# Will this change to a Trainium2 kernel pass its check?

The kernel runs 3 model parts in a row (gemma1b, dsv2, olmo1) on the 8 cores of one Trainium2 chip. It is written with Tile and Bass and kept as a source tree under src/, which a build step joins into one file. The check builds it, runs it in the instruction-level simulator with the race detector on, and compares the outputs with a reference. The source before the change passes.

## The change

~~~diff
--- a/src/olmo1/plan.py
+++ b/src/olmo1/plan.py
@@ -3,9 +3,9 @@
     row = k.sb.row
     row("B", 0, ("o_kT", [128, 96, 128], BF), ("o_w", [128, 3, 16, 256], BF))
     row("C", 0, ("o_keys", [128, 2, 32, 128], BF))
-    at = row("C", 0, ("o_v0", [128, 64, 128], BF), ("y1T", [128, 8, 2, 48], BF), ("o_c", [128, 16, 48], BF), ("o_sq", [128, 16, 48], BF),
-             ("o_mix", [128, 8, 2, 48], BF))
+    at = row("C", 0, ("o_v0", [128, 64, 128], BF), ("o_c", [128, 16, 48], BF), ("o_sq", [128, 16, 48], BF), ("o_mix", [128, 8, 2, 48], BF))
     assert at <= 22656
+    row("A", 44160, ("y1T", [128, 8, 2, 48], BF))
     row("D", 36864, ("o_v1", [128, 16, 128], BF))
     at = row("D", 46272, ("o_v2", [128, 16, 128], BF), ("o_wo", [128, 16, 256], BF))
     assert at == 58560
--- a/src/olmo1/project.py
+++ b/src/olmo1/project.py
@@ -11,7 +11,7 @@
     k.pool.wait(k.pool.last)
     k.m["ones_f"] = k.pool.done(k.nc.gpsimd.memset(sb.tiny("ones_f", [128, 1], F32)[:], 1.0))
 def send(k):
-    k.m["y1T"] = k.exchange.gather(k.sb["y1T"][:], k.sb["y1b"][:, :, 0:48], "R p m t -> S p R m t", after=[k.m["y1b", 0, 1], k.m["xg", 1]])
+    k.m["y1T"] = k.exchange.gather(k.sb["y1T"][:], k.sb["y1b"][:, :, 0:48], "R p m t -> S p R m t", after=[k.m["y1b", 0, 1]])
 def center(k, bank):
     sb, y = k.sb, k.sb["y1T"][:].rearrange("p r m t -> p (r m) t")
     mean, t = column_sums(k, bank, [y[:, j, :] for j in range(16)], sb["over2048"][:], [k.m["y1T"], k.m["over2048"]])
~~~

## Review

The diff moves y1T from row C to row A at offset 44160 and drops the wait on k.m["xg", 1] from the gather in send. Which tiles sit in each row of src/olmo1/plan.py, and how are the rows declared there?

~~~text
$ cat -n src/olmo1/plan.py | sed -n '1,60p'
1	from src.common.kit import BF, F32
2	def place(k):
3	    row = k.sb.row
4	    row("B", 0, ("o_kT", [128, 96, 128], BF), ("o_w", [128, 3, 16, 256], BF))
5	    row("C", 0, ("o_keys", [128, 2, 32, 128], BF))
6	    at = row("C", 0, ("o_v0", [128, 64, 128], BF), ("y1T", [128, 8, 2, 48], BF), ("o_c", [128, 16, 48], BF), ("o_sq", [128, 16, 48], BF),
7	             ("o_mix", [128, 8, 2, 48], BF))
8	    assert at <= 22656
9	    row("D", 36864, ("o_v1", [128, 16, 128], BF))
10	    at = row("D", 46272, ("o_v2", [128, 16, 128], BF), ("o_wo", [128, 16, 256], BF))
11	    assert at == 58560
12	    at = row("D", 40960, ("o_e", [96, 128], F32), ("o_p", [96, 128], BF), ("o_pT", [128, 96], BF), ("o_qk", [128, 4, 48], BF),
13	             ("o_vT", [128, 96], F32), ("o_q", [128, 96], BF), ("o_qxk", [128, 96], F32))
14	    assert at <= 43712
15	    row("D", 25600, ("o_cg", [128, 16, 48], BF))
16	    row("D", 31232, ("o_s", [128, 96], F32))
~~~

The rows are named regions with byte offsets; y1T holds 8*2*48 BF elements per partition and stood after o_v0 in row C, line 6. The diff now puts it at 44160 of row A, which plan.py of olmo1 does not otherwise use. This grep follows the row A from the diff: which tiles does the source place in region A, and at which offsets?

~~~text
$ grep -rnE '"A"|y1T|"xg"' src
src/olmo1/project.py:14:    k.m["y1T"] = k.exchange.gather(k.sb["y1T"][:], k.sb["y1b"][:, :, 0:48], "R p m t -> S p R m t", after=[k.m["y1b", 0, 1], k.m["xg", 1]])
src/olmo1/project.py:16:    sb, y = k.sb, k.sb["y1T"][:].rearrange("p r m t -> p (r m) t")
src/olmo1/project.py:17:    mean, t = column_sums(k, bank, [y[:, j, :] for j in range(16)], sb["over2048"][:], [k.m["y1T"], k.m["over2048"]])
src/olmo1/project.py:18:    k.dve.wait(k.m["y1T"], t)
src/olmo1/plan.py:6:    at = row("C", 0, ("o_v0", [128, 64, 128], BF), ("y1T", [128, 8, 2, 48], BF), ("o_c", [128, 16, 48], BF), ("o_sq", [128, 16, 48], BF),
src/gemma1b/plan.py:6:    row("A", 0, ("x_tok", [128, 3, 1152], BF), ("xT", [128, 9, 384], BF), ("w_k", [128, 9, 256], BF), ("w_v", [128, 9, 256], BF),
src/phases/dsv2.py:29:        inputs.load_down(k, range(6), k.m["xg", 0])
src/common/arena.py:3:ZONES = {"CONST": (0, 8192), "A": (8192, 46080), "B": (54272, 49152), "C": (103424, 47232), "D": (150656, 62176)}
src/dsv2/mlp.py:6:    k.pe.wait(k.m["d_pad"], k.m[w], k.m["xg", h], k.banks.free[bank])
src/dsv2/plan.py:9:    row("A", 0, ("d_gate", [128, 16 * FF + PAD], BF), ("d_up", [128, 16 * FF + PAD], BF))
src/dsv2/out.py:35:    k.m["xg", g] = k.exchange.gather(sb[f"xg{g}"].bitcast(I32)[:], sb["xg_src"].bitcast(I32)[:, g, :], "R p c -> S p R c", after=[a, k.m["xg_src", g], *before])
src/dsv2/out.py:39:    k.dve.wait(k.m["xg", g])
~~~

The grep listed lines naming row A: gemma1b/plan.py line 6 and dsv2/plan.py line 9, where the row of d_gate and d_up of 16*FF+PAD elements starts at 0; arena.py line 3 gives A 46080 bytes. What else does dsv2/plan.py from that hit place, and where do FF and PAD come from?

~~~text
$ cat -n src/dsv2/plan.py | sed -n '1,50p'
1	from src.common.kit import BF, F32
2	from src.dsv2.config import FF, GROUPS, PAD
3	def place(k):
4	    row = k.sb.row
5	    row("C", 0, ("d_wq", [128, 9, 384], BF), ("d_wkv", [128, 9, 192], BF), ("d_lift", [128, 4, 512], BF), ("d_wo", [128, 16, 256], BF),
6	        ("d_down", [128, 6, 2048], BF))
7	    at = row("C", 24704, ("d_wq_raw", [128, 16, 384], BF), ("d_wkv_raw", [128, 16, 192], BF))
8	    assert at <= k.sb.at["d_down"] + 5 * 4096
9	    row("A", 0, ("d_gate", [128, 16 * FF + PAD], BF), ("d_up", [128, 16 * FF + PAD], BF))
10	    at = row("D", 43712, *((f"yr{h}", [128, 8, 11, 16], BF) for h in (0, 1)),
11	             *((f"kvT{h}", [128, 512], BF) for h in (0, 1)), *((f"kv_src{h}", [128, 64], BF) for h in (0, 1)),
12	             *((f"k_raw{h}", [128, 128], BF) for h in (0, 1)))
13	    at = row("D", at, ("qn", [128, 2, 256], BF), ("q_raw", [128, 256], BF), ("q_rot", [128, 256], BF), ("d_t1", [128, 128], F32),
14	        ("d_t2", [128, 128], F32), ("d_cosT", [128, 256], BF), ("d_sinT", [128, 256], BF), ("d_mix_src", [128, 2, 128], BF),
15	        ("k_rot", [128, 256], BF), ("kn", [128, 2, 256], BF), ("fold", [128, 384], F32))
16	    assert k.sb.at["fold"] == 58304 and at <= 60096
17	    row("D", 56768, ("fold2", [128, 384], F32))
18	    row("D", 60096, ("x2", [128, 2, 256], F32))
19	    row("D", 0, ("lat_sq0", [128, 4, 128], BF), ("lat_r0", [128, 128], F32), ("d_prob0", [128, 2, 128], F32), ("d_probn0", [128, 2, 128], BF),
20	        ("d_probT0", [128, 2, 128], BF), ("d_v", [128, 2, 256], BF), ("d_mix0", [128, 8, 2, 128], BF))
21	    row("D", 8704, ("lat_sq1", [128, 4, 128], BF), ("lat_r1", [128, 128], F32), ("d_probn1", [128, 2, 256], BF), ("d_probT1", [128, 2, 256], BF))
22	    row("D", 13312, ("d_mix1", [128, 8, 2, 128], BF))
23	    row("D", 17408, ("xg1", [128, 8, 258], BF), ("d_prob1", [128, 2, 256], F32))
24	    row("D", 27136, ("xg0", [128, 8, 258], BF), ("xg_src", [128, 2, 258], BF))
25	    row("D", 12288, ("x2_sq", [128, 2, 256], BF))
26	    row("D", 0, ("r2", [128, 256], F32), ("d_a", [128, 6, 128], BF))
27	    row("D", 3584, ("y1_tok", [128, 2, 256], BF), *((f"d_hid{g}", [128, 6, n], BF) for g, (_, n) in enumerate(GROUPS)), ("y1b", [128, 2, 256], BF))
28	    row("D", 8704, *((f"d_y_src{g}", [128, 8, 2, n], BF) for g, (_, n) in enumerate(GROUPS)))
29	    for g, place_ in enumerate((58560, 43712, 32768)):
30	        row("D", place_, (f"d_y_dst{g}", [128, 8, 2, GROUPS[g][1]], BF))
~~~

The arena.py hit showed that zone A is 46080 bytes, and the dsv2/plan.py hit that its tiles depend on FF and PAD. This grep follows those two names, and d_gate, d_up and d_pad: what are their values, and who writes and reads the two tiles?

~~~text
$ grep -rnE '\bFF\b|\bPAD\b|d_gate|d_up|d_pad' src
src/gemma1b/config.py:1:TOKENS, D, HEAD, FF = 384, 1152, 256, 864
src/gemma1b/config.py:7:HIDDEN = [(128 * j, min(128, FF - 128 * j)) for j in range(7)]
src/gemma1b/config.py:8:PAD = 128 * 7 - FF
src/gemma1b/config.py:9:PARTS = ((0, 512), (512, FF))
src/gemma1b/inputs.py:5:from src.gemma1b.config import FF, GROUPS, HIDDEN, KT, PAD, PARTS, WINDOW
src/gemma1b/inputs.py:38:def load_up(k, name, part, k0, k1, after=()):
src/gemma1b/inputs.py:40:    out = k.sb[name][:, FF * k0 : FF * k1].rearrange("p (k c) -> p k c", c=FF)[:, :, c0:c1]
src/gemma1b/inputs.py:50:        k.m["pad"] = k.pool.done(k.nc.gpsimd.memset(k.sb[name][:, KT * FF : KT * FF + PAD], 0.0))
src/gemma1b/mlp.py:3:from src.gemma1b.config import EACH, FF, HIDDEN, KT
src/gemma1b/mlp.py:9:            t = mm(k, k.banks.acc(bank, 128, 128), sb[w][:, FF * kt + h0 : FF * kt + h0 + 128], sb[f"hT{g}"][:, :, kt, :],
src/gemma1b/mlp.py:22:            t = mm(k, k.banks.acc(bank, 128, 128), sb[w][:, FF * kt + h0 : FF * kt + h0 + 128], sb[f"hT{g}"][:, :, kt, :],
src/gemma1b/plan.py:2:from src.gemma1b.config import EACH, FF, GROUPS, KT, OWN, PAD
src/gemma1b/plan.py:9:    row("B", 0, ("w_gate", [128, KT * FF + PAD], BF), ("w_up", [128, KT * FF + PAD], BF), ("w_down", [128, 7, 1152], BF))
src/phases/mlp.py:7:    inputs.load_up(k, "w_up", 1, 0, 9, k.m["hT", 0])
src/phases/attention.py:30:        inputs.load_up(k, "w_gate", 0, k0, k0 + 3)
src/phases/attention.py:33:        inputs.load_up(k, "w_up", 0, k0, k0 + 3)
src/phases/attention.py:124:    inputs.load_up(k, "w_up", 0, 6, 9, k.m["w parts", 0].ready)
src/phases/attention.py:125:    inputs.load_up(k, "w_gate", 1, 0, 9)
src/phases/dsv2.py:20:        inputs.load_up(k, "gate", 0, [k.m["y", 0].ready, k.m["x1", 2], k.m["y_attn", 1]])
src/phases/dsv2.py:21:        inputs.load_up(k, "gate", 4, k.m["y", 1].ready)
src/phases/dsv2.py:22:        inputs.load_up(k, "gate", 8, k.m["yr", 1].ready)
src/phases/dsv2.py:26:            inputs.load_up(k, name, k0)
src/phases/dsv2.py:27:        inputs.load_up(k, "up", 12, k.m["d_mix", 0])
src/dsv2/config.py:1:TOKENS, D, FF = 256, 2048, 684
src/dsv2/config.py:5:HIDDEN = [(128 * j, min(128, FF - 128 * j)) for j in range(6)]
src/dsv2/config.py:6:PAD = 128 * 6 - FF
src/dsv2/inputs.py:5:from src.dsv2.config import FF, HIDDEN, PAD
src/dsv2/inputs.py:18:def load_up(k, name, k0, after=()):
src/dsv2/inputs.py:20:    out = k.sb[f"d_{name}"][:, FF * k0 : FF * k1].rearrange("p (k c) -> p k c", c=FF)
src/dsv2/inputs.py:24:    for name in ("d_gate", "d_up"):
src/dsv2/inputs.py:25:        k.m["d_pad"] = k.pool.done(k.nc.gpsimd.memset(k.sb[name][:, 16 * FF : 16 * FF + PAD], 0.0))
src/dsv2/mlp.py:3:from src.dsv2.config import FF, GROUPS, HIDDEN, half
src/dsv2/mlp.py:6:    k.pe.wait(k.m["d_pad"], k.m[w], k.m["xg", h], k.banks.free[bank])
src/dsv2/mlp.py:8:        t = mm(k, k.banks.acc(bank, 128, n), k.sb[w][:, FF * kt + h0 : FF * kt + h0 + 128], k.sb[f"xg{h}"][:, kt // 2, 128 * (kt % 2) + c0 : 128 * (kt % 2) + c0 + n],
src/dsv2/mlp.py:21:    for w, bank, out in (("d_gate", banks[0], _a(k, g)), ("d_up", banks[1], sb[f"d_hid{g}"])):
src/dsv2/plan.py:2:from src.dsv2.config import FF, GROUPS, PAD
src/dsv2/plan.py:9:    row("A", 0, ("d_gate", [128, 16 * FF + PAD], BF), ("d_up", [128, 16 * FF + PAD], BF))
~~~

Values: FF 684 and PAD 84 in dsv2, so d_gate and d_up are 2*(16*684+84)*2 = 44112 bytes from 0, below 44160 if no padding is added; y1T would end at 45696, below 46080. Hazards: shared bytes in A, shifted o_c, o_sq, o_mix in C over d_wo, and the lost order after xg. How does row in arena.py, from the zone hit, align and check tiles?

~~~text
$ cat -n src/common/arena.py | sed -n '1,60p'
1	from concourse import mybir
2	BASE = 16512
3	ZONES = {"CONST": (0, 8192), "A": (8192, 46080), "B": (54272, 49152), "C": (103424, 47232), "D": (150656, 62176)}
4	SIZE = {mybir.dt.bfloat16: 2, mybir.dt.float32: 4}
5	class Arena:
6	    def __init__(self, nc):
7	        self.nc, self.tensors, self.tiny_at = nc, {}, ZONES["CONST"][0]
8	        self.at = {}
9	        self.used = set()
10	        nc.alloc_sbuf_tensor("arena", [128, sum(size for _, size in ZONES.values()) // 2], mybir.dt.bfloat16)
11	    def put(self, name, shape, dtype, zone, at):
12	        size = SIZE[dtype]
13	        for n in shape[1:]:
14	            size *= n
15	        start, room = ZONES[zone]
16	        assert at % 32 == 0 and at + size <= room, (name, zone, at, size, room)
17	        self.at[name] = at
18	        self.tensors[name] = self.nc.alloc_sbuf_tensor_at(name, list(shape), dtype, offset=BASE + start + at)
19	        return self.tensors[name]
20	    def tiny(self, name, shape, dtype):
21	        size = SIZE[dtype]
22	        for n in shape[1:]:
23	            size *= n
24	        at, self.tiny_at = self.tiny_at, self.tiny_at + (size + 31) // 32 * 32
25	        self.used.add(name)
26	        return self.put(name, shape, dtype, "CONST", at)
27	    def row(self, zone, at, *items):
28	        for name, shape, dtype in items:
29	            size = SIZE[dtype]
30	            for n in shape[1:]:
31	                size *= n
32	            self.put(name, shape, dtype, zone, at)
33	            at += (size + 31) // 32 * 32
34	        return at
35	    def __getitem__(self, name):
36	        self.used.add(name)
37	        return self.tensors[name]
~~~

The earlier grep also listed gemma1b/plan.py line 6 as a user of row A. Which bytes of A does the earlier layer occupy in that file, and does a tile there cover 44160 to 45696?

~~~text
$ cat -n src/gemma1b/plan.py | sed -n '1,40p'
1	from src.common.kit import BF, F32
2	from src.gemma1b.config import EACH, FF, GROUPS, KT, OWN, PAD
3	BLOCK = 8704
4	def place(k):
5	    row = k.sb.row
6	    row("A", 0, ("x_tok", [128, 3, 1152], BF), ("xT", [128, 9, 384], BF), ("w_k", [128, 9, 256], BF), ("w_v", [128, 9, 256], BF),
7	        ("w_q", [128, 9, 256], BF), ("w_o", [128, 2, 1152], BF),
8	        *((f"w_{way}{a}", [128, 8, 9, 16 - 8 * a], BF) for way in ("src", "dst") for a in (0, 1)))
9	    row("B", 0, ("w_gate", [128, KT * FF + PAD], BF), ("w_up", [128, KT * FF + PAD], BF), ("w_down", [128, 7, 1152], BF))
10	    row("B", 0, *((f"y0_side{g}", [128, KT, 128], BF) for g in (0, 1)), *((f"y0_rows{g}", [128, 1152], BF) for g in (0, 1)))
11	    row("C", 22656, ("junk", [128, 3, 1152], BF), ("x48", [48, 1152], BF))
12	    at = row("D", 0, ("mask", [128, 2, 384], BF), ("cos", [128, 3, 128], BF), ("sin", [128, 3, 128], BF), ("head_gains", [1, 512], BF),
13	             ("ck", [128, 3, 256], F32), ("sk", [128, 3, 256], F32), ("cq", [128, 2, 256], F32), ("sq", [128, 2, 256], F32),
14	             ("kT", [128, 2, 384], BF), ("qT", [128, 2, 192], BF), ("v", [128, 3, 256], BF), ("t1", [128, 2, 256], F32),
15	             ("t2", [128, 2, 256], F32), ("kr", [128, 2, 256], BF), ("prob", [128, 2, 384], F32), ("probn", [128, 2, 384], BF),
16	             ("probT", [128, 3, 192], BF))
17	    at = row("D", at, ("mixT", [128, 2, 192], BF), ("cos_q", [128, 2, 128], BF), ("sin_q", [128, 2, 128], BF))
18	    assert at <= 32768
19	    at = row("D", 32768, ("xo", [128, KT, OWN], BF), ("x1", [128, KT, OWN], F32), ("nsq", [128, KT, OWN], BF), ("yg", [128, KT, OWN], F32))
20	    for g in range(GROUPS):
21	        at = row("D", at, (f"h_src{g}", [128, KT, EACH], BF), (f"yr_src{g}", [128, KT + 2, EACH], BF))
22	    at = row("D", at, ("y0_tok", [16, 1152], BF))
23	    assert at <= 43712
24	    for g in range(GROUPS):
25	        row("D", BLOCK * g + 4096, (f"y_src{g}", [128, 8, KT, EACH], BF), (f"y_dst{g}", [128, 8, KT, EACH], BF))
26	    row("D", BLOCK * 2, ("hT2", [128, 8, KT, EACH], BF), ("hid2", [128, 7, 128], BF), ("gate2", [128, 7, 128], BF))
27	    at = row("D", 43712, *((f"hT{g}", [128, 8, KT, EACH], BF) for g in (0, 1)), *((f"hid{g}", [128, 7, 128], BF) for g in (0, 1)),
28	             ("act1", [128, 2, 128], BF))
29	    assert at <= 58304
~~~

The grep showed in dsv2/out.py that xg is gathered at line 35 and waited for at line 39. What orders the reads of d_wo before the xg gather in that file?

~~~text
$ cat -n src/dsv2/out.py | sed -n '1,60p'
1	import concourse.bass as bass
2	from src.common.kit import ALU, F32, I32, X
3	from src.common.norms import over_tokens, squares
4	from src.common.ops import copy, mm, ts, tt
5	from src.dsv2.config import EPS, YT
6	def _cols(g):
7	    return slice(128 * g, 128 * g + 128)
8	def w_o(k, g, bank):
9	    sb = k.sb
10	    k.pe.wait(k.m["d_mix", g], k.m["loaded", "d_wo"], k.banks.free[bank])
11	    for m in (0, 1):
12	        for j in range(16):
13	            k.m["d_out", g] = mm(k, k.banks.acc(bank, 128, 128, 128 * m), sb["d_wo"][:, j, 128 * m : 128 * m + 128],
14	                                 sb[f"d_mix{g}"][:, j // 2, j % 2, :], j == 0, j == 15, mark=j == 15)
15	def residual(k, g, bank):
16	    sb, dve = k.sb, k.dve
17	    shape = lambda a: a.rearrange("p (r o t) -> p r o t", r=8, o=1)
18	    dve.wait(k.m["d_out", g], k.m["gains"])
19	    for m in (0, 1):
20	        x = sb[f"yr{g}"][:, :, bass.ds((k.dve_pid * 2 + m) % YT, 1), :]
21	        a = tt(dve, shape(sb["x2"][:, m, _cols(g)]), shape(k.banks.acc(bank, 128, 128, 128 * m)), x, ALU.add)
22	    k.banks.free[bank] = k.m["x2", g] = a
23	    dve.wait(a)
24	    e = tt(dve, sb["xg_src"][:, g, 0:256].rearrange("p (m t) -> p m t", m=2), sb["x2"][:, :, _cols(g)], over_tokens(k.g["d_m"], 128), ALU.mult)
25	    k.m["xg_src", g] = e
26	    k.m["x2_sq", g] = squares(k, sb["x2"][:, :, _cols(g)], a, sb["x2_sq"][:, :, _cols(g)])
27	def send(k, g, bank):
28	    sb = k.sb
29	    k.pe.wait(k.m["x2_sq", g], k.m["ones"], k.banks.free[bank])
30	    for m in (0, 1):
31	        t = mm(k, k.banks.acc(bank, 128, 1), sb["x2_sq"][:, m, _cols(g)], sb["ones"][:, 0:1], m == 0, m == 1, mark=m == 1)
32	    k.dve.wait(t)
33	    a = k.banks.free[bank] = copy(k.dve, sb["xg_src"].bitcast(F32)[:, g, 128:129], k.banks.acc(bank, 128, 1))
34	    before = [k.m["y0b", 2]] if g else []
35	    k.m["xg", g] = k.exchange.gather(sb[f"xg{g}"].bitcast(I32)[:], sb["xg_src"].bitcast(I32)[:, g, :], "R p c -> S p R c", after=[a, k.m["xg_src", g], *before])
36	def start_scales(k, g):
37	    sb = k.sb
38	    total, scale = sb.tiny(f"x2_total{g}", [128, 1], F32), sb.tiny(f"x2_scale{g}", [128, 1], F32)
39	    k.dve.wait(k.m["xg", g])
40	    parts = sb[f"xg{g}"].bitcast(F32)[:, :, 128:129].rearrange("p r c -> p c r")
41	    a = k.dve.done(k.nc.vector.tensor_reduce(out=total[:], in_=parts, axis=X, op=ALU.add))
42	    k.dve.wait(a)
43	    a = ts(k.dve, total[:], total[:], 1.0 / 2048, ALU.mult, EPS, ALU.add)
44	    k.pool.wait(a, k.pool.last)
45	    k.m["x2_scale", g] = tt(k.pool, scale[:], total[:], sb["minus_half"][:], ALU.pow)
46	def end_scales(k, g, bank):
47	    sb, scale = k.sb, k.sb[f"x2_scale{g}"]
48	    k.pe.wait(k.m["x2_scale", g], k.m["ident_f"], k.banks.free[bank])
49	    t = mm(k, k.banks.acc(bank, 128, 128), scale[:].to_broadcast([128, 128]), sb["ident_f"][:], True, True, mark=True)
50	    k.dve.wait(t)
51	    k.m["r2", g] = k.banks.free[bank] = copy(k.dve, sb["r2"][:, _cols(g)], k.banks.acc(bank, 128, 128))
~~~

The diff hunk shows send and center in olmo1/project.py. Around the hunk, who writes and reads y1T, o_c and o_sq in that file, and which waits stand before the first writes?

~~~text
$ cat -n src/olmo1/project.py | sed -n '1,60p'
1	from src.common.kit import ALU, BF, F32
2	from src.common.norms import column_sums, over_tiles, over_tokens, squares
3	from src.common.ops import copy, mm, rsqrt, stt, ts, tt
4	def prepare(k):
5	    sb, dve = k.sb, k.dve
6	    temp = sb.tiny("o_rot_t", [128, 128], F32)
7	    dve.wait(k.m["tables"], k.m["gains"])
8	    a = ts(dve, temp[:], k.c["ident"], k.g["cos"], ALU.mult)
9	    dve.wait(a)
10	    k.m["o_rot"] = stt(dve, sb.tiny("o_rot", [128, 128], BF)[:], k.c["swap128"], k.g["sin"], temp[:], ALU.mult, ALU.add)
11	    k.pool.wait(k.pool.last)
12	    k.m["ones_f"] = k.pool.done(k.nc.gpsimd.memset(sb.tiny("ones_f", [128, 1], F32)[:], 1.0))
13	def send(k):
14	    k.m["y1T"] = k.exchange.gather(k.sb["y1T"][:], k.sb["y1b"][:, :, 0:48], "R p m t -> S p R m t", after=[k.m["y1b", 0, 1], k.m["xg", 1]])
15	def center(k, bank):
16	    sb, y = k.sb, k.sb["y1T"][:].rearrange("p r m t -> p (r m) t")
17	    mean, t = column_sums(k, bank, [y[:, j, :] for j in range(16)], sb["over2048"][:], [k.m["y1T"], k.m["over2048"]])
18	    k.dve.wait(k.m["y1T"], t)
19	    k.m["o_c"] = k.banks.free[bank] = tt(k.dve, sb["o_c"][:], y, over_tiles(mean, 16), ALU.subtract)
20	    k.dve.wait(k.m["o_c"])
21	    k.m["o_cg"] = tt(k.dve, sb["o_cg"][:], sb["o_c"][:], over_tokens(k.g["o_a"], 48), ALU.mult)
22	    k.m["o_sq"] = squares(k, sb["o_c"][:], k.m["o_c"], sb["o_sq"][:])
23	def project(k, i, bank):
24	    out = k.banks.acc(bank, 128, 288).rearrange("p (t b) -> p t b", t=6)
25	    k.pe.wait(k.m["o_cg"], k.m["o_w", i], k.banks.free[bank] if i == 0 else None)
26	    for part in (2 * i, 2 * i + 1):
27	        for j in range(16):
28	            k.m["o_qkv"] = mm(k, out[:, part, :], k.sb["o_w"][:, i, j, 128 * (part % 2) : 128 * (part % 2) + 128], k.sb["o_cg"][:, j, :], j == 0, j == 15, mark=j == 15)
29	def token_scales(k, bank):
30	    sb = k.sb
31	    scale = sb.tiny("o_scale", [128, 48], F32)
32	    var, t = column_sums(k, bank, [sb["o_sq"][:, j, :] for j in range(16)], sb["over2048"][:], [k.m["o_sq"]])
33	    k.act.wait(t)
34	    k.m["o_scale"] = k.banks.free[bank] = rsqrt(k, scale[:], scale[:], var, 1.0, sb["eps"][:])
35	def rotate(k, bank, qkv_bank):
36	    sb, dve = k.sb, k.dve
37	    qkv = k.banks.acc(qkv_bank, 128, 288).rearrange("p (t b) -> p t b", t=6)
38	    dve.wait(k.m["o_qkv"], k.m["o_scale"], k.m["y0 read"])
39	    a = tt(dve, sb["o_qk"][:], qkv[:, 0:4, :], over_tiles(sb["o_scale"][:], 4), ALU.mult)
40	    k.m["o_vT"] = k.banks.free[qkv_bank] = tt(dve, sb["o_vT"][:].rearrange("p (h b) -> p h b", h=2), qkv[:, 4:6, :], over_tiles(sb["o_scale"][:], 2), ALU.mult)
41	    k.pe.wait(a, k.m["o_rot"], k.banks.free[bank])
42	    rot = k.banks.acc(bank, 128, 192)
43	    t = mm(k, rot, sb["o_rot"][:], sb["o_qk"][:].rearrange("p a b -> p (a b)"), True, True, mark=True)
44	    dve.wait(t)
45	    k.m["o_q"] = copy(dve, sb["o_q"][:], rot[:, 0:96])
46	    dve.wait(k.m["o_q"])
47	    k.m["o_qxk"] = k.banks.free[bank] = tt(dve, sb["o_qxk"][:], sb["o_q"][:], rot[:, 96:192], ALU.mult)
~~~

Gemma's row A ends at 39168 and rows step by 32-byte rounding, so d_up ends at 22080+22056=44136 and its next slot at 44160; y1T fits to 45696. Moved o_c (16384 to 17920) lies on d_wo (14464 to 22656), read by PE in w_o. In phases/dsv2.py from the grep hits, in what order do w_o, residual and send stand?

~~~text
$ cat -n src/phases/dsv2.py | sed -n '1,80p'
1	from src.dsv2 import attend, inputs, lift, mlp, out, project
2	from src.gemma1b import finish
3	from src.gemma1b import mlp as g_mlp
4	from src.phases.mlp import gemma1b_down, late_end
5	def queries(k, g, banks):
6	    for part, bank in zip((2, 0, 1), banks):
7	        project.query_tile(k, g, part, bank)
8	    project.rotate_queries(k, g, banks[0])
9	def lift_half(k, g, banks):
10	    a, b, c, d = banks
11	    lift.latent_squares(k, g)
12	    lift.keys(k, g, 0, a)
13	    lift.keys(k, g, 1, b)
14	    lift.latent_scales(k, g, c)
15	    lift.values(k, g, d)
16	    lift.scale_keys(k, g, 0, a)
17	    lift.scale_keys(k, g, 1, b)
18	def stream_for_mlp(k, part):
19	    if part == 0:
20	        inputs.load_up(k, "gate", 0, [k.m["y", 0].ready, k.m["x1", 2], k.m["y_attn", 1]])
21	        inputs.load_up(k, "gate", 4, k.m["y", 1].ready)
22	        inputs.load_up(k, "gate", 8, k.m["yr", 1].ready)
23	    elif part == 1:
24	        inputs.load_tiles(k, "w_o", 0, 16, k.m["kvT", 0].ready)
25	        for name, k0 in (("gate", 12), ("up", 0), ("up", 4), ("up", 8)):
26	            inputs.load_up(k, name, k0)
27	        inputs.load_up(k, "up", 12, k.m["d_mix", 0])
28	    else:
29	        inputs.load_down(k, range(6), k.m["xg", 0])
30	def first_half(k):
31	    project.latents(k, 0, 4)
32	    late_end(k)
33	    project.rotate_keys(k, 0, 5)
34	    queries(k, 0, (5, 6, 7))
35	    g_mlp.late_product(k, 2)
36	    lift_half(k, 0, (4, 5, 2, 3))
37	    project.latents(k, 1, 0)
38	    attend.scores(k, 0, 0, 6)
39	    attend.scores(k, 0, 1, 7)
40	    attend.softmax(k, 0, (6, 7))
41	    project.rotate_keys(k, 1, 1)
42	    queries(k, 1, (5, 0, 1))
43	    attend.turn_probs(k, 0, 0, 2)
44	    attend.turn_probs(k, 0, 1, 3)
45	    attend.mix(k, 0, 0, 6)
46	    attend.mix(k, 0, 1, 7)
47	    finish.spread_rows(k, 0)
48	def second_half(k):
49	    gemma1b_down(k, 2)
50	    lift_half(k, 1, (4, 5, 0, 1))
51	    out.w_o(k, 0, 3)
52	    out.residual(k, 0, 3)
53	    attend.scores(k, 1, 0, 4)
54	    attend.scores(k, 1, 1, 5)
55	    out.send(k, 0, 2)
56	    mlp.zero_rows(k)
57	    finish.spread_rows(k, 1)
58	    attend.softmax(k, 1, (4, 5))
59	    finish.turn_all_rows(k, 0, (0, 1))
60	    finish.start(k, 2, 6)
61	    finish.end(k, 2, 7)
62	    attend.turn_probs(k, 1, 0, 2)
63	    attend.turn_probs(k, 1, 1, 3)
64	    attend.mix(k, 1, 0, 0)
65	    attend.mix(k, 1, 1, 1)
66	def dsv2_attention(k):
67	    stream_for_mlp(k, 0)
68	    first_half(k)
69	    stream_for_mlp(k, 1)
70	    second_half(k)
71	    stream_for_mlp(k, 2)
72	    finish.turn_all_rows(k, 1, (2, 3))
~~~

The file puts w_o for group 0 at line 51 and residual at 52; the calls for group 1, and center, are not there. This grep over src/ follows w_o, residual, send, center and y1b from the diff and those lines: where are the later calls, who makes y1b, and where is the class behind exchange.gather?

~~~text
$ grep -rnE 'y1b|\.w_o\(|out\.residual|\bsend\(|center\(|class .*:|def gather|def second|start_scales|mlp\.(hidden|down|gate|up)|o_c"|o_sq|o_mix|o_v0' src
src/olmo1/inputs.py:11:    out = k.sb["o_v0"][:, first : first + 32, :] if part < 2 else k.sb[f"o_v{part - 1}"][:]
src/olmo1/project.py:13:def send(k):
src/olmo1/project.py:14:    k.m["y1T"] = k.exchange.gather(k.sb["y1T"][:], k.sb["y1b"][:, :, 0:48], "R p m t -> S p R m t", after=[k.m["y1b", 0, 1], k.m["xg", 1]])
src/olmo1/project.py:15:def center(k, bank):
src/olmo1/project.py:19:    k.m["o_c"] = k.banks.free[bank] = tt(k.dve, sb["o_c"][:], y, over_tiles(mean, 16), ALU.subtract)
src/olmo1/project.py:20:    k.dve.wait(k.m["o_c"])
src/olmo1/project.py:21:    k.m["o_cg"] = tt(k.dve, sb["o_cg"][:], sb["o_c"][:], over_tokens(k.g["o_a"], 48), ALU.mult)
src/olmo1/project.py:22:    k.m["o_sq"] = squares(k, sb["o_c"][:], k.m["o_c"], sb["o_sq"][:])
src/olmo1/project.py:32:    var, t = column_sums(k, bank, [sb["o_sq"][:, j, :] for j in range(16)], sb["over2048"][:], [k.m["o_sq"]])
src/olmo1/plan.py:6:    at = row("C", 0, ("o_v0", [128, 64, 128], BF), ("y1T", [128, 8, 2, 48], BF), ("o_c", [128, 16, 48], BF), ("o_sq", [128, 16, 48], BF),
src/olmo1/plan.py:7:             ("o_mix", [128, 8, 2, 48], BF))
src/olmo1/attend.py:53:        v = sb["o_v0"][:, s, :] if s < 64 else sb[f"o_v{s // 16 - 3}"][:, s % 16, :]
src/olmo1/attend.py:58:        k.m["o_mix"] = k.exchange.gather(sb["o_mix"][:].rearrange("p r h b -> p r (h b)"), sb["o_q"][:], "R p f -> S p R f", after=[a])
src/olmo1/out.py:5:    k.pe.wait(k.m["o_mix"], k.m["o_wo"], k.banks.free[bank])
src/olmo1/out.py:8:            t = mm(k, out[:, m, :], sb["o_wo"][:, j, 128 * m : 128 * m + 128], sb["o_mix"][:, j // 2, j % 2, :], j == 0, j == 15, mark=j == 15)
src/olmo1/out.py:11:    k.m["y2b"] = k.banks.free[bank] = tt(k.dve, y2[:], out, sb["y1b"][:, :, 0:48], ALU.add)
src/gemma1b/finish.py:21:def send(k, g, bank):
src/gemma1b/out.py:64:def second_start(k, g, scale=None, ready=None):
src/gemma1b/out.py:73:def second_squares(k, g):
src/gemma1b/out.py:79:def send(k, g, after=()):
src/gemma1b/out.py:81:def second_end(k, g, bank):
src/gemma1b/out.py:100:        send(k, 2)
src/phases/last.py:10:    up = lambda g, j: mlp.up_tile(k, g, j, UP[j % 2])
src/phases/last.py:13:            mlp.down(k, g, n // 2, n % 2, banks[n], n % 2 == 1)
src/phases/last.py:15:    out.start_scales(k, 0)
src/phases/last.py:24:    out.w_o(k, 1, 4)
src/phases/last.py:25:    out.residual(k, 1, 4)
src/phases/last.py:27:    out.send(k, 1, 4)
src/phases/last.py:42:    project.send(k)
src/phases/last.py:43:    inputs.load_wo(k, [k.m["y1b", 0, 1], k.m["d_mix", 1].read])
src/phases/last.py:47:    out.start_scales(k, 1)
src/phases/last.py:55:    project.center(k, 4)
src/phases/last.py:81:    o_out.w_o(k, 4)
src/phases/mlp.py:15:        mlp.down_part(k, g, c, banks[c], c == 1)
src/phases/mlp.py:38:        mlp.up_tile(k, g, j, UP[j % 2])
src/phases/mlp.py:44:        mlp.down_part(k, n // 3, n % 3, bank, n % 3 == 1)
src/phases/mlp.py:53:    finish.send(k, 0, 5)
src/phases/mlp.py:61:    finish.send(k, 1, 4)
src/phases/attention.py:89:def second_queries(k):
src/phases/attention.py:112:    out.send(k, 0)
(63 lines in all)
~~~

The grep placed w_o and residual for group 1 at last.py 24 and 25, send at 42, center at 55; where the exchange class stands was not shown, as the list was cut. In last.py from those hits, does y1b of group 0 follow residual of group 1, and what stands after the gather?

~~~text
$ cat -n src/phases/last.py | sed -n '1,80p'
1	from src.common import act_tables
2	from src.common.warm import warm
3	from src.dsv2 import mlp, out, rows
4	from src.gemma1b import finish
5	from src.olmo1 import attend, inputs, project
6	from src.olmo1 import out as o_out
7	from src.phases.keys import turn_keys
8	from src.phases.mlp import UP
9	def dsv2_mlp_and_olmo1(k):
10	    up = lambda g, j: mlp.up_tile(k, g, j, UP[j % 2])
11	    def down(g, *quads, banks=(0, 1, 2, 3)):
12	        for n in quads:
13	            mlp.down(k, g, n // 2, n % 2, banks[n], n % 2 == 1)
14	    act_tables.use(k, "silu")
15	    out.start_scales(k, 0)
16	    warm(k, 5, 5)
17	    out.end_scales(k, 0, 5)
18	    for j in range(6):
19	        up(0, j)
20	    mlp.silu(k, 0)
21	    mlp.product(k, 0)
22	    up(1, 0)
23	    down(0, 0, 1, 2, 3, banks=(5, 6, 7, 5))
24	    out.w_o(k, 1, 4)
25	    out.residual(k, 1, 4)
26	    project.prepare(k)
27	    out.send(k, 1, 4)
28	    k.m["kT free"] = [k.m["up done", 2], k.m["rows", "y0_0"], k.m["rows", "y0_1"]]
29	    inputs.load_keys(k, 0, k.m["query", 1, 1])
30	    for i in range(3):
31	        inputs.load_projection(k, i, k.m["down 1", 2])
32	    inputs.load_keys(k, 1, [k.m["kn", 1, 1], k.m["d_v", 1], k.m["d_out", 1]])
33	    up(1, 1)
34	    turn_keys(k, (4, 5), 0, 1)
35	    up(1, 2), up(1, 3)
36	    turn_keys(k, (4, 5), 2, 3)
37	    inputs.load_keys(k, 2, k.m["keys read", 0])
38	    up(1, 4), up(1, 5)
39	    mlp.silu(k, 1)
40	    finish.turn_rows(k, 2, (4, 5))
41	    mlp.finish(k, 0, 6)
42	    project.send(k)
43	    inputs.load_wo(k, [k.m["y1b", 0, 1], k.m["d_mix", 1].read])
44	    inputs.load_values(k, 2, k.m["y0 read"])
45	    inputs.load_values(k, 3, ())
46	    mlp.product(k, 1)
47	    out.start_scales(k, 1)
48	    down(1, 0, 1, 2, 3)
49	    finish.send_rows(k)
50	    out.end_scales(k, 1, 5)
51	    act_tables.use(k, "exp")
52	    up(2, 0)
53	    up(2, 1)
54	    turn_keys(k, (6, 7), 4, 5)
55	    project.center(k, 4)
56	    for i in range(3):
57	        project.project(k, i, 5)
58	    project.token_scales(k, 4)
59	    turn_keys(k, (6, 7), 6, 7)
60	    inputs.load_values(k, 1, k.m["keys read", 1])
61	    up(2, 2)
62	    project.rotate(k, 4, 5)
63	    mlp.finish(k, 1, 4)
64	    turn_keys(k, (6, 7), 8, 9, 10, 11)
65	    inputs.load_values(k, 0, k.m["keys read", 2])
66	    rows.rows(k, 0, 5)
67	    for name in ("y0_0", "y0_1", "y0_2", "y1_0"):
68	        k.finished.output(k.sp, name)
69	    attend.scores(k, 0, 96, 4)
70	    up(2, 3)
71	    attend.turn_scores(k, 4, 5, 6)
72	    attend.softmax(k, 5, 6)
73	    up(2, 4)
74	    up(2, 5)
75	    attend.turn_probs(k, 5, 6)
76	    act_tables.use(k, "silu")
77	    mlp.silu(k, 2)
78	    mlp.product(k, 2)
79	    attend.mix(k, 0, 96, 4)
80	    down(2, 0, 1, 2, 3)
~~~

Finish for y1b 0 (line 41) and center (line 55) stand after w_o and residual of group 1, of which residual waits DVE on d_out 1; no earlier o_c writer is seen. Still open: whether gather itself leans on xg 1, by a shared semaphore or buffer. This grep follows exchange.gather from the hunk: which semaphores and which waits does it use?

~~~text
$ grep -rnE '[Ee]xchange|gather|after\b|remote|semaphore|clear' src/common
src/common/finished.py:3:        self.k, self.sem = k, k.tc.alloc_semaphore("finished")
src/common/finished.py:7:        sem = self.landed[name] = self.k.tc.alloc_semaphore(f"landed_{name}")
src/common/kit.py:4:from src.common.exchange import Exchange
src/common/kit.py:26:        self.exchange = Exchange(self)
src/common/stream.py:7:        self.ring = [k.tc.alloc_semaphore(f"stream{i}") for i in range(depth)]
src/common/stream.py:8:    def load(self, out, in_, after=(), run=None):
src/common/stream.py:10:        sp.wait(after)
src/common/lanes.py:7:        self.sem = tc.alloc_semaphore(f"lane_{name}")
src/common/consts.py:26:        self.lane, self.sem, self.count = lane, k.tc.alloc_semaphore(name), 0
src/common/exchange.py:4:class Exchange:
src/common/exchange.py:8:    def _send(self, after, out, in_, **word):
src/common/exchange.py:10:        pool.wait(after)
src/common/exchange.py:12:        arrived, read = self.k.tc.alloc_semaphore(f"arrived{n}"), self.k.tc.alloc_semaphore(f"read{n}")
src/common/exchange.py:13:        trigger = pool.eng.remote_dma_broadcast_einops(out, in_, remote_sem=arrived, local_sem=read, **word)
src/common/exchange.py:14:        mark = Mark(arrived, trigger.ins.remote_sem_inc())
src/common/exchange.py:15:        mark.read = Mark(read, pool.eng.remote_dma_broadcast_local_sem_inc)
src/common/exchange.py:16:        mark.ready = after
src/common/exchange.py:24:        self.all_read.append(self.gather(landing[:], sb["prime_src"][:], "R p c -> S p R c", after=[self.k.m["prime_src"]]))
src/common/exchange.py:25:    def gather(self, out, in_, word=None, after=()):
src/common/exchange.py:26:        return self._send(after, out, in_, repeat=word or "R p f -> S R p f")
src/common/exchange.py:27:    def scatter(self, out, in_, word, after=()):
src/common/exchange.py:28:        return self._send(after, out, in_, rearrange=word)
~~~

The lines show that each send allocates its own arrived and read semaphores (exchange.py 12 to 15), after being only waited on by Pool and kept as ready. They do not show what Pool does between. Open: the engine of mlp.finish, whose body was not read, and whether a later Pool instruction leaned on the dropped wait. Does the check on the changed kernel pass?

## Verdict

1. The change moves y1T from C (over d_wo) to A at 44160, shifts o_c, o_sq and o_mix down 1536 bytes, and drops the wait on xg 1 before its gather.
2. Formerly xg 1, received from all cores, showed that every core had read d_wo in w_o(1) before a peer wrote y1T over it.
3. Row A: d_gate and d_up take 22056 bytes each, stepped by 22080, so d_up ends at 44136; Gemma's row ends at 39168. y1T ends at 45696, within 46080. The grep for "A" showed no other row there, so a peer may write early.
4. o_c (16384 to 17920) and o_sq (to 19456) still lie on d_wo (14464 to 22656). center writes o_c on DVE after residual(1), whose DVE wait is on d_out 1 (last.py 25 and 55, out.py 18). This closes them.
5. o_mix (19456 to 20992) is written by peers after their o_q, which needs y1T from this core. Its send follows y1b 0, called after residual(1). That y1b is made on DVE is likely, not read.
6. Semaphores: exchange.py 12 allocates a pair per send, so no arrived or read semaphore is shared between sends. A wait is removed and none added, so no cycle arises from the change.
7. Weightiest risk: item 5 and unread Pool work leaning on the dropped wait. Both are weighed as likely safe, so the kernel likely passes.

Forecast: passes.

## The check

~~~text
tile_stack_gemma1b_dsv2_olmo1.py: 47 modules, 1876 lines
Relative error of output 0 in the simulator: 5.175e-03
Relative error of output 1 in the simulator: 6.809e-03
Relative error of output 2 in the simulator: 7.753e-03
1 passed
~~~

## What the pass rests on

The check passed, which answers the last question and does not show why. The safety rests most on the offset 44160 of y1T, above the end of d_up at 44136. In dsv2/mlp.py from its hit, which part of d_up does up_tile read for each j and kt, and does finish pass through PE and DVE?

~~~text
$ cat -n src/dsv2/mlp.py | sed -n '1,80p'
1	from src.common.kit import ACT, ALU
2	from src.common.ops import act_copy, activate, copy, mm, tt
3	from src.dsv2.config import FF, GROUPS, HIDDEN, half
4	def _product(k, g, j, w, bank):
5	    (_, n), (h, c0), h0 = GROUPS[g], half(g), HIDDEN[j][0]
6	    k.pe.wait(k.m["d_pad"], k.m[w], k.m["xg", h], k.banks.free[bank])
7	    for kt in range(16):
8	        t = mm(k, k.banks.acc(bank, 128, n), k.sb[w][:, FF * kt + h0 : FF * kt + h0 + 128], k.sb[f"xg{h}"][:, kt // 2, 128 * (kt % 2) + c0 : 128 * (kt % 2) + c0 + n],
9	               kt == 0, kt == 15, mark=kt == 15)
10	    return t
11	def zero_rows(k):
12	    for g in range(3):
13	        for rows in (slice(32, 64), slice(64, 128)):
14	            k.pool.wait(k.pool.last)
15	            k.m["d_zeros"] = k.pool.done(k.nc.gpsimd.memset(k.sb[f"d_hid{g}"][rows, 5, :], 0.0))
16	def _a(k, g):
17	    c0 = half(g)[1]
18	    return k.sb["d_a"][:, :, c0 : c0 + GROUPS[g][1]]
19	def up_tile(k, g, j, banks):
20	    sb, (c0, n), size = k.sb, GROUPS[g], HIDDEN[j][1]
21	    for w, bank, out in (("d_gate", banks[0], _a(k, g)), ("d_up", banks[1], sb[f"d_hid{g}"])):
22	        t = _product(k, g, j, w, bank)
23	        k.dve.wait(t, k.m["r2", half(g)[0]], k.m["d_hid", 1] if g == 2 else None, k.m["d_zeros"])
24	        k.m["d_ab", g] = k.banks.free[bank] = tt(k.dve, out[0:size, j, 0:n], k.banks.acc(bank, size, n), sb["r2"][0:size, c0 : c0 + n], ALU.mult)
25	def _parts(j0, j1):
26	    return [(slice(0, 128), slice(j0, min(j1, 5)))] * (j0 < 5) + [(slice(0, HIDDEN[-1][1]), slice(5, 6))] * (j1 == 6)
27	def silu(k, g, j0=0, j1=6):
28	    k.act.wait(k.m["d_ab", g])
29	    for rows, tiles in _parts(j0, j1):
30	        a = _a(k, g)[rows, tiles, :]
31	        k.m["d_silu", g] = activate(k, a, a, ACT.Silu)
32	def product(k, g, j0=0, j1=6):
33	    k.dve.wait(k.m["d_silu", g])
34	    for rows, tiles in _parts(j0, j1):
35	        hid = k.sb[f"d_hid{g}"][rows, tiles, :]
36	        k.m["d_hid", g] = tt(k.dve, hid, _a(k, g)[rows, tiles, :], hid, ALU.mult)
37	def down(k, g, i, quad, bank, on_act):
38	    sb, n, src = k.sb, GROUPS[g][1], k.sb[f"d_y_src{g}"]
39	    y = k.banks.acc(bank, 128, 4 * n).rearrange("p (s t) -> p s t", s=4)
40	    k.pe.wait(k.m["d_down"], k.m["d_hid", g], k.banks.free[bank])
41	    for s in range(4):
42	        m = 2 * (4 * quad + s) + i
43	        for j in range(6):
44	            t = mm(k, y[:, s, :], sb["d_down"][:, j, 128 * m : 128 * m + 128], sb[f"d_hid{g}"][:, j, :], j == 0, j == 5, mark=j == 5)
45	    lane = k.act if on_act else k.dve
46	    lane.wait(t)
47	    out = src[:, 4 * quad : 4 * quad + 4, i, :]
48	    e = k.banks.free[bank] = act_copy(k, out, y) if on_act else copy(k.dve, out, y)
49	    k.m["d_y part", g, i, quad] = e
50	    dst = sb[f"d_y_dst{g}"]
51	    if quad and g == 2:
52	        k.m["d_y", g, i] = k.exchange.scatter(dst[:, :, i, :], src[:, :, i, :], "R p S t -> S p R t", after=[k.m["d_y part", g, i, b] for b in (0, 1)])
53	    elif quad and i:
54	        parts = [k.m["d_y part", g, a, b] for a in (0, 1) for b in (0, 1)]
55	        k.m["d_y", g, 0] = k.m["d_y", g, 1] = k.exchange.scatter(dst[:], src[:], "R p S i t -> S p R i t", after=parts)
56	def finish(k, g, bank, tiles=(0, 1)):
57	    sb, (c0, n), count = k.sb, GROUPS[g], len(tiles)
58	    y, tile_ = k.banks.acc(bank, 128, count * n), slice(tiles[0], tiles[-1] + 1)
59	    k.pe.wait([k.m["d_y", g, i] for i in tiles], k.banks.free[bank])
60	    for r in range(8):
61	        t = mm(k, y, k.c["ident"], sb[f"d_y_dst{g}"][:, r, tile_, :], r == 0, r == 7, mark=r == 7)
62	    k.dve.wait(t)
63	    cols, y = slice(c0, c0 + n), y.rearrange("p (i t) -> p i t", i=count)
64	    e = k.banks.free[bank] = tt(k.dve, sb["y1b"][:, tile_, cols], y, sb["x2"][:, tile_, cols], ALU.add)
65	    for i in tiles:
66	        k.m["y1b", g, i] = e
~~~

The open point is which check speaks first when a peer writes over bytes that PE still reads through d_up. This grep in lib/ follows the conflict message and the race exceptions: where are the conflict message and the race exceptions raised?

~~~text
$ grep -rnE 'potentially conflicting|RaceCondition|race_detect' lib/concourse
(library or docs, not printed)
~~~

up_tile reads both weight tiles to kt 15, and finish makes y1b on DVE behind PE, which closes the earlier open point on y1b. The grep in lib/ pointed to race_detector.pyi and to batches in bass_interp.py 579 and 814; it did not show which check speaks first. With y1T at 43008, which exception is raised, and at which read?

The offset 44160 keeps y1T above d_up, which ends at 44136. The dropped xg 1 wait guarded the reads of d_wo, whose bytes y1T has left; xg 1 is sent at last.py 27, before the calls of up for group 2, so it did not cover their reads of d_up. At 43008 y1T covers d_up from element (43008-22080)/2 = 10464, which is kt 15, column 204. up_tile(2, 1) reads columns 128 to 256 of kt 15. If the gather has landed, as is likely, that read finds bytes of y1T in place of weights.

~~~diff
--- a/src/olmo1/plan.py
+++ b/src/olmo1/plan.py
@@ -5,7 +5,7 @@
     row("C", 0, ("o_keys", [128, 2, 32, 128], BF))
     at = row("C", 0, ("o_v0", [128, 64, 128], BF), ("o_c", [128, 16, 48], BF), ("o_sq", [128, 16, 48], BF), ("o_mix", [128, 8, 2, 48], BF))
     assert at <= 22656
-    row("A", 44160, ("y1T", [128, 8, 2, 48], BF))
+    row("A", 43008, ("y1T", [128, 8, 2, 48], BF))
     row("D", 36864, ("o_v1", [128, 16, 128], BF))
     at = row("D", 46272, ("o_v2", [128, 16, 128], BF), ("o_wo", [128, 16, 256], BF))
     assert at == 58560
~~~

Likely bad read: the matmul of src/dsv2/mlp.py line 8 reads d_up for group 2, j 1, kt 15 and should find bytes last written through y1T, likely reported as "potentially conflicting with". A RaceCondition from the race detector could come first instead.

~~~text
tile_stack_gemma1b_dsv2_olmo1.py: 47 modules, 1876 lines
E   concourse.bass_interp.WorkerRaceCondition: Worker process crashed during simulation: 1 (exit code 1), 2 (exit code 1), 3 (exit code 1), 4 (exit code 1), 5 (exit code 1), 6 (exit code 1), 7 (exit code 1), 8 (exit code 1)
E   Worker 1 raised bass_rust.RaceCondition: Multi-core race on timed_kernel/y1T_225: prior op issued by core 0, current op issued by core 3 (detected on core 0)
E   WRITE(timed_kernel/y1T_225) without proper synchronization with prior op READ(timed_kernel/d_up_166) which is core 0 PE instruction #1601, but this WRITE is only synchronized with core 0 PE instructions through #1455.
E   Prior Instruction I-3078 :  PE Matmult out=[dt.float32@bank3_set:[[512, 128], [1, 80]]] in=[dt.bfloat16@timed_kernel/xg0_202_set+1982:[[2064, 128], [1, 80]], dt.bfloat16@timed_kernel/d_up_166_set+10644:[[11028, 128], [1, 128]]] start_tensor_calc=False stop_tensor_calc=True tile_size=(128, 128) tile_position=(0, 0)  update:S[lane_pe]++1 layer=timed_kernel
E   Current Instruction I-3214 :  PL RemoteDMABroadcastHostgenTriggerAnt wait:S[lane_dve]>=241 out=[dt.bfloat16@timed_kernel/y1T_225_set:[[768, 128], [1, 768]]] in=[dt.bfloat16@timed_kernel/y1b_211_set:[[512, 128], [256, 2], [1, 48]]] contiguous_bytes=96 remote_sem=172 remote_sem_name=arrived18 local_sem_update=SyncUpdate(sync_type='semaphore', id=173, ant_name='read18', update_mode='sem-add-imm', update_value=16, update_reg=None) src_stride_d=0 src_stride_i=262144 src_stride_j=512 dst_stride_s=192 dst_stride_i=262144 dst_stride_j=96 dim_i=128 dim_j=2 dst_shared=False cce=0 cce_dtype=0 replica_group_size=8 port_peer_only=False  layer=timed_kernel
E   Prior READ AP: PhysicalAccessPattern(ap=[[11028, 128], [1, 128]], offset=10644, dtype=dt.bfloat16, dynamic_ap_info=None, memref='timed_kernel/d_up_166', memsetref='timed_kernel/d_up_166_set', shape_register=None, bass_ap=None)
E   Current WRITE AP: PhysicalAccessPattern(ap=[[768, 128], [48, 2], [1, 48]], offset=288, dtype=dt.bfloat16, dynamic_ap_info=None, memref='timed_kernel/y1T_225', memsetref='timed_kernel/y1T_225_set', shape_register=None, bass_ap=None)
E   Shadow view of prior READ:1552
E   Shadow view of current WRITE:1884
E   Prior Instruction Traceback:
E     File "test_sim_stack_gemma1b_dsv2_olmo1.py", line 1161, in test_tile_stack_gemma1b_dsv2_olmo1
E       _rtest()
E     File "test_sim_stack_gemma1b_dsv2_olmo1.py", line 867, in test_tile_stack_gemma1b_dsv2_olmo1
E       _ret = tile_stack_gemma1b_dsv2_olmo1_kernel(tc, ins, outs)
E     File "src/main.py:29, in tile_stack_gemma1b_dsv2_olmo1_kernel
E       schedule__run(k)
E     File "src/schedule.py:7, in schedule__run
E       phases_last__dsv2_mlp_and_olmo1(k)
E     File "src/phases/last.py:35, in phases_last__dsv2_mlp_and_olmo1
E       up(1, 2), up(1, 3)
E     File "src/phases/last.py:10, in <lambda>
E       up = lambda g, j: dsv2_mlp__up_tile(k, g, j, phases_mlp__UP[j % 2])
E     File "src/dsv2/mlp.py:22, in dsv2_mlp__up_tile
E       t = dsv2_mlp___product(k, g, j, w, bank)
E     File "src/dsv2/mlp.py:8, in dsv2_mlp___product
E       t = common_ops__mm(k, k.banks.acc(bank, 128, n), k.sb[w][:, dsv2_config__FF * kt + h0 : dsv2_config__FF * kt + h0 + 128], k.sb[f"xg{h}"][:, kt // 2, 128 * (kt % 2) + c0 : 128 * (kt % 2) + c0 + n],
E     File "src/common/ops.py:3, in common_ops__mm
E       inst = k.nc.tensor.matmul(out, lhsT=lhsT, rhs=rhs, start=start, stop=stop)
E   Current Instruction Traceback:
E     File "test_sim_stack_gemma1b_dsv2_olmo1.py", line 1161, in test_tile_stack_gemma1b_dsv2_olmo1
E       _rtest()
E     File "test_sim_stack_gemma1b_dsv2_olmo1.py", line 867, in test_tile_stack_gemma1b_dsv2_olmo1
E       _ret = tile_stack_gemma1b_dsv2_olmo1_kernel(tc, ins, outs)
E     File "src/main.py:29, in tile_stack_gemma1b_dsv2_olmo1_kernel
E       schedule__run(k)
E     File "src/schedule.py:7, in schedule__run
E       phases_last__dsv2_mlp_and_olmo1(k)
E     File "src/phases/last.py:42, in phases_last__dsv2_mlp_and_olmo1
E       olmo1_project__send(k)
E     File "src/olmo1/project.py:14, in olmo1_project__send
...
E       trigger = pool.eng.remote_dma_broadcast_einops(out, in_, remote_sem=arrived, local_sem=read, **word)
E     File "concourse/bass.py", line 830, in remote_dma_broadcast_einops
E   (The other workers' errors are in this exception's `raised`, and on stderr.)
1 failed
~~~

## Why

In src/olmo1/plan.py the change moves y1T off bytes of row C shared with d_wo, whose reads in w_o(1) the xg 1 wait covered, to offset 44160 of row A, above d_up, which ends at 44136. That run passed; with y1T at 43008, over the end of d_up, the run raised RaceCondition. The runs do not isolate the dropped wait or the shifted o_c, o_sq and o_mix.

The forecast for 43008 slipped in looking only at calls of up for group 2. The reported race was core 3's y1T write against core 0's read #1601 in up(1, 3), called before project.send in last.py; the write was synchronized with core 0's PE only through #1455.

The y1T write held over d_wo behind xg 1, held without that wait on bytes clear of d_up, and raced on bytes of d_up.

Read before the verdict: src/olmo1/plan.py:1-60, src/dsv2/plan.py:1-50, src/common/arena.py:1-60, src/gemma1b/plan.py:1-40, src/dsv2/out.py:1-60, src/olmo1/project.py:1-60, src/phases/dsv2.py:1-80, src/phases/last.py:1-80.
